# Will this change to a Trainium2 kernel pass its check?

The kernel runs 3 model parts in a row (opt, t5dec, granited) on the 8 cores of one Trainium2 chip. It is written with Tile and Bass and kept as a source tree under src/, which a build step joins into one file. The check builds it, runs it in the instruction-level simulator with the race detector on, and compares the outputs with a reference. The source before the change passes.

## The change

~~~diff
--- a/src/common/vectors.py
+++ b/src/common/vectors.py
@@ -1,10 +1,10 @@
 from src.common.consts import boot, const
 from src.common.kit import BF16, F32, G, J, P
 class ByFeature:
-    def __init__(self, kit, vectors):
-        self.kit, self.count = kit, {name: v.shape[0] for name, v in vectors.items()}
+    def __init__(self, kit, name, vectors, ring):
+        self.kit, self.name, self.count = kit, name, {name: v.shape[0] for name, v in vectors.items()}
         self.rows = J * sum(self.count.values())
-        self.raw = kit.arena.tile("row", [self.rows, 4 * P], BF16, 1)
+        self.raw = kit.arena.place(f"raw_{name}", kit.arena.plan[ring][0], [self.rows, 4 * P], BF16)
         at = 0
         for name, v in vectors.items():
             n = J * self.count[name]
@@ -16,7 +16,7 @@
         cols = self.raw[:].rearrange("n (p g) -> n g p", g=G)
         for g in range(G):
             kit.nc.tensor.transpose(ps[:, g * rows : (g + 1) * rows], cols[:, g, :], kit.ident[:rows, :rows])
-        out = const(kit, "v_features", [P, rows // J, J * G], F32)
+        out = const(kit, f"v_{self.name}", [P, rows // J, J * G], F32)
         kit.nc.vector.tensor_copy(out=out[:].rearrange("p n (j g) -> p (n j) g", g=G), in_=ps[:, : G * rows].rearrange("p (g n) -> p n g", g=G))
         at, parts = 0, {}
         for name, n in self.count.items():
--- a/src/opt/chain.py
+++ b/src/opt/chain.py
@@ -8,18 +8,21 @@
 from src.opt.config import CHUNKS, EPS, LAYERS, SCALE
 class Opt:
     def __init__(self, kit):
-        self.kit, self.xs, self.v, self.done, self.result = kit, None, None, Counter(), {}
+        self.kit, self.xs, self.v, self.done, self.result = kit, None, {}, Counter(), {}
         self.stage = Counter()
         self.hids = Permits(2)
     def own_tokens(self):
-        yield from self.kit.stream.need("optxown")
+        yield from self.kit.stream.need("optown")
         yield lambda: self.done[0, "projected"] > 0
         self.xs = intake.own_tokens(self.kit)
     def take_vectors(self, v):
-        kit, self.v = self.kit, v
+        kit = self.kit
+        self.v |= v
+        if "b_q" not in v:
+            return
         b = const(kit, "o_bq8", [P, LAYERS, 2], F32)
         kit.nc.vector.tensor_scalar(out=b[:], in0=v["b_q"], scalar1=SCALE, scalar2=None, op0=ALU.mult)
-        v["b_q"] = b
+        self.v["b_q"] = b
     def passed(self, l, *names):
         for n in names:
             self.done[l, n] += 1
@@ -45,7 +48,7 @@
             if l:
                 h = yield from self.normed(c, l, "g_a", "b_a")
             else:
-                h = yield from intake.normed(kit, c, lambda: self.v and (self.v["g_a"][:, 0, :], self.v["b_a"][:, 0, :]))
+                h = yield from intake.normed(kit, c, lambda: (self.v["g_a"][:, 0, :], self.v["b_a"][:, 0, :]))
             yield lambda: l == 0 or done[l - 1, "attended"] == CHUNKS
             if c == 0:
                 self.cache = attention.Cache(kit)
--- a/src/opt/intake.py
+++ b/src/opt/intake.py
@@ -5,10 +5,9 @@
 from src.common.weave import Soon
 from src.opt.config import CHUNKS, EPS
 OWN = CHUNKS * CHUNK.n
-STAGED = [("row", 0), ("t_ck", 0), ("t_cv", 0)]
+WARM = 36
 def rows(kit, c):
-    ring, k = STAGED[c]
-    tile = kit.arena.place(f"x_rows{c}", kit.arena.plan[ring][k], [P, D], BF16)
+    tile = kit.boxes.out_tiles[c - 1] if c else kit.arena.place("x_rows0", kit.arena.plan["t_ck"][0], [P, D], BF16)
     src = kit.ins["opt_x"][c * P : (c + 1) * P, :]
     kit.stream.fill(tile, [(tile[:, a : a + D // 2], src[:, a : a + D // 2]) for a in (0, D // 2)])
     return tile
@@ -16,14 +15,10 @@
     raw = kit.arena.place("x_raw", kit.arena.plan["o_hid"][0], [OWN, D], BF16)
     x, pid = kit.ins["opt_x"], kit.nc.sync.partition_id()
     spans = [(0, FIRST, 0), (FIRST, CHUNK.n - FIRST, CORES * FIRST)] + [(c * CHUNK.n, CHUNK.n, c * P) for c in (1, 2)]
-    for at, own, first in spans:
-        kit.nc.sync.dma_start(out=raw[at : at + own, :], in_=x[bass.ds(pid * own + first, own), :])
+    kit.stream.fill(raw, [(raw[at : at + own, :], x[bass.ds(pid * own + first, own), :]) for at, own, first in spans])
     return raw
-def plan(kit, *names):
-    for n in names:
-        kit.stream.plan(f"optx{n}", 0, lambda n=n: own_rows(kit) if n == "own" else rows(kit, n))
 def own_tokens(kit):
-    raw, ps, out = kit.stream.get("optxown"), kit.arena.turn(), []
+    raw, ps, out = kit.stream.get("optown"), kit.arena.turn(), []
     for k, cols in enumerate(by_feature(raw[:])):
         kit.flip(ps[:, k * OWN : (k + 1) * OWN], cols)
     turned = ps[:, : 16 * OWN].rearrange("p (k c i) -> p c k i", c=CHUNKS, i=CHUNK.n)
@@ -32,13 +27,18 @@
         kit.nc.vector.tensor_copy(out=CHUNK.grid(x[:]), in_=turned[:, c])
         out.append(x)
     return out
+def warm(kit):
+    acc = kit.arena.acc()
+    for n in range(WARM):
+        kit.nc.tensor.matmul(acc[:, :P], lhsT=kit.ident[:], rhs=kit.ident[:], start=True, stop=True)
 def normed(kit, c, gain_bias):
     nc, out = kit.nc, kit.boxes.full(c)
     yield from kit.stream.need(f"optx{c}")
     x = kit.stream.get(f"optx{c}")
     norm.rows(kit, x[:], EPS)
     yield Soon(5.5)
-    yield lambda: gain_bias() is not None
+    if not c:
+        warm(kit)
     gain, bias = gain_bias()
     order, cols, slots = kit.ident if c else kit.order_0, by_feature(x[:]), CHUNK.slots(out)
     for first in range(0, len(cols), 4):
--- a/src/opt/weights.py
+++ b/src/opt/weights.py
@@ -1,17 +1,18 @@
 from src.common import vectors
 from src.common.kit import G, J, P
-def features(kit):
-    return {n: kit.ins["opt_" + n] for n in ("g_a", "b_a", "b_o", "g_m", "b_m", "b_down")}
+FIRST_VECTORS = ("g_a", "b_a")
+def features(kit, first):
+    return {n: kit.ins["opt_" + n] for n in (FIRST_VECTORS if first else ("b_o", "g_m", "b_m", "b_down"))}
 def biases(kit):
-    i = kit.ins
-    rows = [i["opt_" + n].rearrange("l (a p) -> (l a) p", p=P) for n in ("b_q", "b_k", "b_v")]
-    parts = [vectors.interleaved(kit, "b_up", i["opt_b_up"]), vectors.transposed(kit, "b_qkv", rows)]
-    yield [next(p) for p in parts]
-    up, cols = [next(p) for p in parts]
-    v = {"b_up": up}
-    for n, name in enumerate(("b_q", "b_k", "b_v")):
-        v[name] = cols[:, 4 * n : 4 * n + 4].rearrange("p (l a) -> p l a", a=2)
-    yield v
+    rows = [kit.ins["opt_" + n].rearrange("l (a p) -> (l a) p", p=P) for n in ("b_q", "b_k", "b_v")]
+    part = vectors.transposed(kit, "b_qkv", rows)
+    yield next(part)
+    cols = next(part)
+    yield {n: cols[:, 4 * a : 4 * a + 4].rearrange("p (l a) -> p l a", a=2) for a, n in enumerate(("b_q", "b_k", "b_v"))}
+def hidden_biases(kit):
+    part = vectors.interleaved(kit, "b_up", kit.ins["opt_b_up"])
+    yield next(part)
+    yield {"b_up": next(part)}
 def by_feature(w):
     return w.rearrange("(j p g) n -> p j (g n)", j=J, g=G)
 def square(kit, w):
--- a/src/schedule.py
+++ b/src/schedule.py
@@ -37,7 +37,7 @@
     def __init__(self, kit):
         self.kit = kit
         consts.identity(kit)
-        self.features = ByFeature(kit, opt_weights.features(kit) | t5_weights.features(kit))
+        self.features = ByFeature(kit, "first", opt_weights.features(kit, True), "x_out")
         self.biases = opt_weights.biases(kit)
         next(self.biases)
         consts.make(kit)
@@ -46,11 +46,13 @@
         self.loads()
     def loads(self):
         kit = self.kit
-        intake.plan(kit, 0)
+        rows = [lambda c=c: kit.stream.plan(f"optx{c}", 0, lambda: intake.rows(kit, c)) for c in range(3)]
+        rows[0]()
         opt_weights.plan_attention(kit, 0, "vk")
-        intake.plan(kit, "own", 1)
+        rows[1]()
         opt_weights.plan_attention(kit, 0, "q")
-        intake.plan(kit, 2)
+        kit.stream.plan("optown", 0, lambda: intake.own_rows(kit))
+        rows[2]()
         opt_weights.plan_attention(kit, 0, "o")
         opt_weights.plan_up(kit, 0)
         kit.stream.plan("slower", 0, kit.stream.slower)
@@ -73,13 +75,19 @@
         for c in (1, 2):
             w.add(lambda c=c: CHUNKS + self.opt.stage[c], self.opt.chain(c))
         w.add(LATE, self.turn_vectors())
-        w.add(LATE, self.opt.own_tokens())
+        w.add(CHUNKS - 1, self.opt.own_tokens())
         w.add(LATE, self.outputs())
         w.run()
     def turn_vectors(self):
-        self.vectors = self.features.turn()
-        yield
-        self.opt.take_vectors(self.vectors | next(self.biases))
+        kit = self.kit
+        yield 1.9
+        self.opt.take_vectors(self.features.turn() | next(self.biases))
+        features = ByFeature(kit, "features", opt_weights.features(kit, False) | t5_weights.features(kit), "x_out")
+        biases = opt_weights.hidden_biases(kit)
+        next(biases)
+        yield 12.0
+        self.vectors = features.turn()
+        self.opt.take_vectors(self.vectors | next(biases))
     def prepare(self):
         kit = self.kit
         yield lambda: self.opt.done[0, "projected"] == 3
~~~

## Review

The change moves the staging of rows 1 and 2 into out tiles, that of row 0 to t_ck, and the raw tiles of ByFeature to the place of the x_out ring. This read of src/schedule.py is to find out in which order the tiles are placed and which process runs when.

~~~text
$ cat -n src/schedule.py | sed -n '1,80p'
1	from contextlib import ExitStack
2	from concourse import mybir
3	from src.common import collect, consts
4	from src.common.arena import Arena
5	from src.common.exchange import Exchange
6	from src.common.groups import CHUNK, FIRST
7	from src.common.kit import CORES, TABLES, P, Kit
8	from src.common.mailbox import Mailboxes
9	from src.common.pipeline import Pipeline
10	from src.common.stream import Stream
11	from src.common.vectors import ByFeature
12	from src.common.weave import Permits, Weaver
13	from src.granited import weights as granite_weights
14	from src.granited.layer import Granite
15	from src.layout import plan
16	from src.opt import intake
17	from src.opt import weights as opt_weights
18	from src.opt.chain import Opt
19	from src.t5dec import weights as t5_weights
20	from src.t5dec.layer import Layer as T5
21	SENDS = 60
22	E = mybir.EngineType
23	BY_HAND = {E.PE, E.Activation, E.DVE, E.Pool}
24	LOADS, CRITICAL, CHUNKS, SOURCE, KEYS, LATE = 0, 1, 10, 15, 16, 20
25	def run(tc, ins, outs):
26	    kit = Kit(tc, ins, outs)
27	    with ExitStack() as stack:
28	        kit.arena = Arena(kit, stack, plan())
29	        kit.boxes = Mailboxes(kit)
30	        kit.exchange = Exchange(kit, stack, kit.boxes.all, SENDS)
31	        kit.weaver, kit.stream, kit.pipeline = Weaver(kit), Stream(kit), Pipeline(kit)
32	        kit.rows, kit.scores = Permits(len(kit.arena.plan["row"])), Permits(2)
33	        stack.enter_context(tc.manual_schedule(engines=BY_HAND))
34	        kit.nc.scalar.preload_act_table_set(TABLES)
35	        Program(kit).run()
36	class Program:
37	    def __init__(self, kit):
38	        self.kit = kit
39	        consts.identity(kit)
40	        self.features = ByFeature(kit, opt_weights.features(kit) | t5_weights.features(kit))
41	        self.biases = opt_weights.biases(kit)
42	        next(self.biases)
43	        consts.make(kit)
44	        consts.masks(kit)
45	        self.opt = Opt(kit)
46	        self.loads()
47	    def loads(self):
48	        kit = self.kit
49	        intake.plan(kit, 0)
50	        opt_weights.plan_attention(kit, 0, "vk")
51	        intake.plan(kit, "own", 1)
52	        opt_weights.plan_attention(kit, 0, "q")
53	        intake.plan(kit, 2)
54	        opt_weights.plan_attention(kit, 0, "o")
55	        opt_weights.plan_up(kit, 0)
56	        kit.stream.plan("slower", 0, kit.stream.slower)
57	        t5_weights.plan_source_weights(kit)
58	        t5_weights.plan_source(kit, 0)
59	        opt_weights.plan_down(kit, 0)
60	        opt_weights.plan_attention(kit, 1, "vkqo")
61	        t5_weights.plan_source(kit, 1)
62	        opt_weights.plan_up(kit, 1)
63	        opt_weights.plan_down(kit, 1)
64	        for q in (2, 3):
65	            t5_weights.plan_source(kit, q)
66	        t5_weights.plan_layer(kit)
67	        granite_weights.plan(kit)
68	    def run(self):
69	        kit, w = self.kit, self.kit.weaver
70	        w.add(LOADS, kit.stream.loader())
71	        w.add(CRITICAL, self.critical())
72	        w.add(SOURCE, self.prepare())
73	        for c in (1, 2):
74	            w.add(lambda c=c: CHUNKS + self.opt.stage[c], self.opt.chain(c))
75	        w.add(LATE, self.turn_vectors())
76	        w.add(LATE, self.opt.own_tokens())
77	        w.add(LATE, self.outputs())
78	        w.run()
79	    def turn_vectors(self):
80	        self.vectors = self.features.turn()
~~~

The lines showed the order: consts.identity, then ByFeature, then biases, then consts.make and masks, then loads; generators are added to the weaver at line 70 on. This read of the rest of src/schedule.py is to find which later steps use self.vectors and the out tiles.

~~~text
$ cat -n src/schedule.py | sed -n '79,150p'
79	    def turn_vectors(self):
80	        self.vectors = self.features.turn()
81	        yield
82	        self.opt.take_vectors(self.vectors | next(self.biases))
83	    def prepare(self):
84	        kit = self.kit
85	        yield lambda: self.opt.done[0, "projected"] == 3
86	        self.t5 = T5(kit, self.vectors)
87	        kit.weaver.add(LATE, self.late_constants())
88	        yield
89	        yield from self.t5.mem.task()
90	    def late_constants(self):
91	        yield 60.0
92	        granite = Granite(self.kit, self.vectors["granite"][:, 0, :])
93	        yield 20.0
94	        granite.make()
95	        self.granite = granite
96	        self.kit.weaver.add(KEYS, self.granite.keys())
97	    def critical(self):
98	        kit, opt = self.kit, self.opt
99	        yield from opt.chain(0)
100	        self.x0 = collect.rounded(kit, CHUNK, opt.result[0], 0)
101	        x = yield from self.t5.task(self.x0, self.leave_attention)
102	        self.x1 = collect.rounded(kit, CHUNK, x, 1)
103	        yield lambda: self.late is not None
104	        kit.stream.extend(kit.arena.plan["w_rest"])
105	        kit.weaver.add(KEYS, self.t5_rows())
106	        yield from self.granite.task(CHUNK.grid(self.x1[:])[:, :, :FIRST], kit.outs[2][:, :])
107	    def leave_attention(self):
108	        assert self.opt.done[1, "attended"] == 3
109	        self.kit.stream.extend(self.kit.arena.plan["w_attention"])
110	    def spans(self, y, box):
111	        n = CORES * FIRST
112	        return [(0, FIRST, y[:n, :], box[:n, :]), (FIRST, CHUNK.n - FIRST, y[n:P, :], box[n:, :])]
113	    def t5_rows(self):
114	        box = self.kit.boxes.out_tiles[1]
115	        yield from collect.send(self.kit, CHUNK, self.x1, self.spans(self.kit.outs[1], box), lambda: self.granite.layer == 0)
116	        yield 8.0
117	        self.granite.own(box[: CORES * FIRST, :])
118	    late = granite = None
119	    def outputs(self):
120	        kit, opt, box, y0 = self.kit, self.opt, self.kit.boxes, self.kit.outs[0]
121	        yield lambda: 0 in opt.result
122	        yield from collect.send(kit, CHUNK, self.x0, self.spans(y0, box.out_tiles[0]))
123	        yield lambda: len(opt.result) == 3
124	        self.late = [collect.rounded(kit, CHUNK, opt.result[c], 1 + c) for c in (1, 2)]
125	        for c in (1, 2):
126	            span = (0, CHUNK.n, y0[c * P : (c + 1) * P, :], box.rows_tiles[c][:])
127	            used, lulls = kit.exchange.used, kit.lulls
128	            lull = lambda: kit.exchange.used > used + 2 and kit.lulls > lulls
129	            yield from collect.send(kit, CHUNK, self.late[c - 1], [span], lull, lambda: kit.exchange.arrived)
~~~

The lines showed prepare passing self.vectors to T5 at line 86 once done of 0 and projected is 3, and box.out_tiles used at lines 114 and 122. This read of src/layout.py is to find the offsets of x_out, t_ck, o_hid and the mailboxes.

~~~text
$ cat -n src/layout.py | sed -n '1,41p'
1	from src.common.consts import CONSTS
2	from src.common.mailbox import BOXES
3	from src.common.stream import SLOT
4	from src.granited.plan import RINGS as GRANITED
5	from src.opt import plan as opt
6	from src.t5dec import plan as t5
7	LIMIT = 212_700
8	KB = 1024
9	SHARED = [
10	    ("row", 4 * KB, 2),
11	    ("x_out", KB // 2, 4),
12	    ("n_sq", KB, 2),
13	    ("n_t", KB, 2),
14	    ("n_stat", 128, 8),
15	    ("n_part", 128, 4),
16	    ("a_stat", 32, 16),
17	]
18	def stack(plan, base, rings):
19	    for name, size, slots in rings:
20	        assert name not in plan and size % 32 == 0, name
21	        plan[name] = [base + k * size for k in range(slots)]
22	        base += size * slots
23	    return base
24	def slots(base, end):
25	    return [base + 2 * SLOT * k for k in range((end - base) // (2 * SLOT))]
26	def plan():
27	    out = {}
28	    boxes = stack(out, 0, CONSTS)
29	    source = stack(out, boxes, BOXES)
30	    shared = stack(out, source, t5.EARLY)
31	    early = stack(out, shared, SHARED)
32	    later = stack(out, early, opt.RINGS)
33	    assert stack(out, out["a_prob"][0], t5.SCORED) <= later
34	    stack(out, later, [("boot", KB // 2, 9)])
35	    tail = stack(out, later, t5.RINGS)
36	    end = stack(out, tail, opt.TAIL)
37	    assert stack(out, tail, GRANITED) <= end
38	    out["w"] = slots(-(-end // 32) * 32, LIMIT)
39	    out["w_attention"] = slots(source, shared) + slots(early, later)
40	    out["w_rest"] = slots(out["w_attention"][-1] + 2 * SLOT, tail)
41	    return out
~~~

This read of src/common/weave.py is to find how a numeric yield, a lambda yield and a Soon yield order the generators.

~~~text
$ cat -n src/common/weave.py | sed -n '1,40p'
1	class Soon(float):
2	    pass
3	class Task:
4	    def __init__(self, gen, rank):
5	        self.gen, self.rank, self.ready, self.cond, self.soon = gen, rank, 0.0, None, False
6	    def runnable(self):
7	        return self.cond is None or self.cond()
8	class Weaver:
9	    def __init__(self, kit):
10	        self.kit, self.now, self.tasks = kit, 0.0, []
11	    def add(self, rank, gen):
12	        task = Task(gen, rank if callable(rank) else lambda: rank)
13	        task.ready = self.now
14	        self.tasks.append(task)
15	    def pick(self):
16	        able = [t for t in self.tasks if t.runnable()]
17	        assert able, f"at {self.now:.0f} us every task waits for another"
18	        self.now = max(self.now, min(t.ready for t in able))
19	        return min((t for t in able if t.ready <= self.now), key=lambda t: (not t.soon, t.rank()))
20	    def run(self):
21	        while self.tasks:
22	            task = self.pick()
23	            before = self.kit.pe
24	            try:
25	                item = next(task.gen)
26	            except StopIteration:
27	                self.tasks.remove(task)
28	                item = None
29	            self.now += self.kit.pe - before
30	            task.soon = isinstance(item, Soon)
31	            task.cond, task.ready = (item, self.now) if callable(item) else (None, self.now + (item or 0.0))
32	class Permits:
33	    def __init__(self, n):
34	        self.open = list(range(n))
35	    def free(self):
36	        return bool(self.open)
37	    def take(self):
38	        return self.open.pop(0)
39	    def give(self, k):
40	        self.open.append(k)
~~~

This read of src/common/stream.py is to find what need, get, plan and fill do, and on which queue fill issues its transfers.

~~~text
$ cat -n src/common/stream.py | sed -n '1,74p'
1	import math
2	from src.common.kit import BF16, P
3	SLOT = 4096
4	PARTS = 4
5	class Stream:
6	    def __init__(self, kit):
7	        self.kit = kit
8	        self.offsets = kit.arena.plan["w"]
9	        self.open, self.held, self.views, self.tiles, self.due = list(range(len(self.offsets))), {}, {}, {}, {}
10	        self.lanes = [kit.tc.alloc_semaphore(f"lane{n}") for n in range(3)]
11	        self.loads, self.clock, self.queue = 0, 0.0, []
12	        self.run, self.pace = 512, 3.6
13	        self.stores, self.finished = [], False
14	    def plan(self, name, slots, load):
15	        self.queue.append((name, slots, load))
16	    def slower(self):
17	        self.lanes, self.run, self.pace = self.lanes[:2], 256, 4.8
18	    def loader(self):
19	        while self.queue:
20	            name, slots, load = self.queue.pop(0)
21	            if slots:
22	                yield lambda: len(self.open) >= slots
23	            self.name, self.tiles[name] = name, []
24	            self.views[name] = load()
25	            self.due[name] = self.clock
26	            yield
27	        self.finished = True
28	        for out, box in self.stores:
29	            self.kit.nc.sync.dma_start(out=out, in_=box)
30	    def store(self, out, box):
31	        if self.finished:
32	            self.kit.nc.sync.dma_start(out=out, in_=box)
33	        else:
34	            self.stores.append((out, box))
35	    def need(self, *names):
36	        yield lambda: all(n in self.views for n in names)
37	        yield max(0.0, max(self.due[n] for n in names) - self.kit.weaver.now)
38	    def get(self, name):
39	        return self.views[name]
40	    def free(self, *names):
41	        for n in names:
42	            self.open += self.held.pop(n)
43	            del self.views[n]
44	    def extend(self, offsets):
45	        self.open += range(len(self.offsets), len(self.offsets) + len(offsets))
46	        self.offsets = self.offsets + offsets
47	    def slot(self):
48	        k = self.open.pop(0)
49	        self.held.setdefault(self.name, []).append(k)
50	        self.tiles[self.name].append(self.kit.arena.place(f"w{k}", self.offsets[k], [P, SLOT], BF16))
51	        return self.tiles[self.name][-1]
52	    def fill(self, tile, moves):
53	        sync = self.kit.nc.sync
54	        lane = self.lanes[self.loads % len(self.lanes)]
55	        self.loads += 1
56	        size = sum(math.prod(src.shape) for _, src in moves) / (P * SLOT)
57	        self.clock = max(self.clock, self.kit.weaver.now) + self.pace * size
58	        with self.kit.tc.tile_critical(name=f"load{self.loads}", done={(lane, 16 * len(moves)): [tile]}):
59	            for out, src in moves:
60	                sync.dma_start(out=out, in_=src).then_inc(lane, 16)
61	    def flat(self, src):
62	        n, tile = src.shape[1], self.slot()
63	        ways = max(1, min(4, n // self.run))
64	        runs = [t.rearrange("p (r n) -> p r n", n=n if ways == 1 else self.run) for t in (tile[:, :n], src)]
65	        self.fill(tile, [[r[:, a::ways, :] for r in runs] for a in range(ways)])
66	        return tile[:, :n]
67	    def blocks(self, src):
68	        _, a, n = src.shape
69	        tile = self.slot()
70	        view = tile[:, : a * n].rearrange("p (a n) -> p a n", n=n)
71	        runs = [(at, min(at + self.run, n)) for at in range(0, n, self.run)]
72	        step = a if len(runs) > 1 else -(-a // PARTS)
73	        self.fill(tile, [[t[:, b : b + step, at:end] for t in (view, src)] for at, end in runs for b in range(0, a, step)])
74	        return view
~~~

This read of src/opt/chain.py is to find when self.v is first read and which keys each reader needs.

~~~text
$ cat -n src/opt/chain.py | sed -n '1,74p'
1	from collections import Counter
2	from src.common import norm, residual
3	from src.common.consts import const
4	from src.common.groups import CHUNK
5	from src.common.kit import ALU, BF16, F32, P
6	from src.common.weave import Permits
7	from src.opt import attention, ffn, intake, weights
8	from src.opt.config import CHUNKS, EPS, LAYERS, SCALE
9	class Opt:
10	    def __init__(self, kit):
11	        self.kit, self.xs, self.v, self.done, self.result = kit, None, None, Counter(), {}
12	        self.stage = Counter()
13	        self.hids = Permits(2)
14	    def own_tokens(self):
15	        yield from self.kit.stream.need("optxown")
16	        yield lambda: self.done[0, "projected"] > 0
17	        self.xs = intake.own_tokens(self.kit)
18	    def take_vectors(self, v):
19	        kit, self.v = self.kit, v
20	        b = const(kit, "o_bq8", [P, LAYERS, 2], F32)
21	        kit.nc.vector.tensor_scalar(out=b[:], in0=v["b_q"], scalar1=SCALE, scalar2=None, op0=ALU.mult)
22	        v["b_q"] = b
23	    def passed(self, l, *names):
24	        for n in names:
25	            self.done[l, n] += 1
26	            if self.done[l, n] == CHUNKS:
27	                self.kit.stream.free(f"opt{l}{n}")
28	    def normed(self, c, l, gain, bias):
29	        h = self.kit.arena.tile("h_own", [P, CHUNK.width], BF16, c)
30	        pair = lambda: (self.v[gain][:, l, :], self.v[bias][:, l, :])
31	        yield from norm.layer_norm(self.kit, CHUNK, self.xs[c][:], pair, EPS, h[:], c)
32	        return (yield from residual.share(self.kit, CHUNK, h, c))
33	    def added(self, c, l, step, bias, m, name):
34	        kit, tiles = self.kit, range(m.shape[1])
35	        yield lambda: self.xs is not None
36	        new = residual.own(kit, CHUNK, 2 * c + step)
37	        residual.add_bias(kit, CHUNK, self.xs[c], self.v[bias][:, l, :], new)
38	        reads = [m, *kit.stream.tiles[name]]
39	        rows = yield from residual.send_sums(kit, CHUNK, [m[:, a, :] for a in tiles], kit.stream.get(name), reads, c)
40	        self.stage[c] += 1
41	        self.xs[c] = residual.fold(kit, CHUNK, rows, new, new)
42	    def chain(self, c):
43	        kit, s, done = self.kit, self.kit.stream, self.done
44	        for l in range(LAYERS):
45	            if l:
46	                h = yield from self.normed(c, l, "g_a", "b_a")
47	            else:
48	                h = yield from intake.normed(kit, c, lambda: self.v and (self.v["g_a"][:, 0, :], self.v["b_a"][:, 0, :]))
49	            yield lambda: l == 0 or done[l - 1, "attended"] == CHUNKS
50	            if c == 0:
51	                self.cache = attention.Cache(kit)
52	            names = [f"opt{l}{n}" for n in "qkv"]
53	            yield from s.need(*names)
54	            bias = {n: self.v[n][:, l, :] for n in ("b_q", "b_k", "b_v")}
55	            q = yield from attention.project(kit, h, c, [s.get(n) for n in names], bias, self.cache)
56	            done[l, "projected"] += 1
57	            self.passed(l, *"qkv")
58	            yield lambda: done[l, "projected"] > c
59	            mix = yield from attention.mix(kit, q, c, self.cache)
60	            done[l, "attended"] += 1
61	            yield from s.need(f"opt{l}o")
62	            yield from self.added(c, l, 1, "b_o", mix, f"opt{l}o")
63	            self.passed(l, "o")
64	            h = yield from self.normed(c, l, "g_m", "b_m")
65	            yield from s.need(f"opt{l}up")
66	            yield self.hids.free
67	            slot = self.hids.take()
68	            hid = yield from ffn.hidden(kit, h, s.get(f"opt{l}up"), self.v["b_up"][:, l, :], slot)
69	            self.passed(l, "up")
70	            yield from s.need(f"opt{l}down")
71	            yield from self.added(c, l, 0, "b_down", hid, f"opt{l}down")
72	            self.hids.give(slot)
73	            self.passed(l, "down")
74	        self.result[c] = self.xs[c]
~~~

src/layout.py line 34 puts boot at later, where line 35 also starts t5.RINGS, and the change moves x_rows0 to t_ck. This read of src/t5dec/plan.py is to find where t_ck lies against the nine boot slots.

~~~text
$ cat -n src/t5dec/plan.py | sed -n '1,16p'
1	EARLY = [
2	    ("t_ck", 4096, 1),
3	    ("t_cv", 4096, 1),
4	]
5	RINGS = [
6	    ("t_q", 512, 1),
7	    ("t_kv", 1024, 1),
8	    ("t_v", 512, 1),
9	    ("t_mix", 512, 1),
10	    ("t_hid", 1280, 1),
11	    ("t_gate", 512, 2),
12	]
13	SCORED = [
14	    ("t_prob", 2048, 2),
15	    ("t_turned", 2048, 2),
16	]
~~~

src/t5dec/plan.py put t_ck in EARLY, away from boot. The raw tiles of ByFeature move to the x_out ring, four slots of 512 bytes at src/layout.py line 11. This grep over src is to find each user of x_out, row, t_ck, t_cv, o_hid and out_tiles.

~~~text
$ grep -rnE 'x_out|"row"|t_ck|t_cv|o_hid|out_tiles|box_out|kit\.rows|n_sq|"n_t"' src
src/schedule.py:32:        kit.rows, kit.scores = Permits(len(kit.arena.plan["row"])), Permits(2)
src/schedule.py:114:        box = self.kit.boxes.out_tiles[1]
src/schedule.py:122:        yield from collect.send(kit, CHUNK, self.x0, self.spans(y0, box.out_tiles[0]))
src/common/norm.py:18:    sq = kit.arena.tile("n_sq", [P, grp.width], F32)
src/common/norm.py:24:    squares = arena.place("n_squares", arena.plan["n_sq"][0], [P, D], BF16)
src/common/norm.py:48:    t = arena.tile("n_t", [P, grp.width], F32)
src/common/norm.py:58:    t = kit.arena.tile("n_t", [P, grp.width], F32)
src/common/mailbox.py:3:BOXES = [("box_rows", 4096, 3), ("box_full", 4096, 3), ("box_hidden", 2048, 1), ("box_out", 4096, 2)]
src/common/mailbox.py:10:        self.out_tiles = [tile("box_out", 2048) for _ in range(2)]
src/common/mailbox.py:11:        self.all = [t[:] for t in (*self.rows_tiles, *self.full_tiles, self.hidden_tile, *self.out_tiles)]
src/common/vectors.py:7:        self.raw = kit.arena.tile("row", [self.rows, 4 * P], BF16, 1)
src/common/collect.py:3:    x16 = kit.arena.tile("x_out", [P, grp.width], BF16, k)
src/common/collect.py:8:    yield kit.rows.free
src/common/collect.py:9:    slot = kit.rows.take()
src/common/collect.py:10:    rows = arena.tile("row", [grp.n, 2048], BF16, slot)
src/common/collect.py:25:    kit.rows.give(slot)
src/common/residual.py:8:    yield kit.rows.free
src/common/residual.py:9:    k = kit.rows.take()
src/common/residual.py:10:    y = arena.tile("row", [grp.total, 2048], BF16, k)
src/common/residual.py:18:    kit.rows.give(k)
src/t5dec/plan.py:2:    ("t_ck", 4096, 1),
src/t5dec/plan.py:3:    ("t_cv", 4096, 1),
src/t5dec/memory.py:7:        self.k = kit.arena.tile("t_ck", [P, 2, CORES * P], BF16)
src/t5dec/memory.py:8:        self.v = kit.arena.tile("t_cv", [P, CORES, COLS], BF16)
src/t5dec/memory.py:35:                yield kit.rows.free
src/t5dec/memory.py:36:                slot = kit.rows.take()
src/t5dec/memory.py:37:                mem = kit.arena.tile("row", [P, KT, P], BF16, slot)
src/t5dec/memory.py:42:                kit.rows.give(slot)
src/layout.py:10:    ("row", 4 * KB, 2),
src/layout.py:11:    ("x_out", KB // 2, 4),
src/layout.py:12:    ("n_sq", KB, 2),
src/layout.py:13:    ("n_t", KB, 2),
src/opt/intake.py:8:STAGED = [("row", 0), ("t_ck", 0), ("t_cv", 0)]
src/opt/intake.py:16:    raw = kit.arena.place("x_raw", kit.arena.plan["o_hid"][0], [OWN, D], BF16)
src/opt/plan.py:11:    ("o_hid", 2048, 2),
src/opt/ffn.py:8:    hid = arena.tile("o_hid", [P, HT, P], BF16, slot)
~~~

Open hazards include lane counts, box_out writes by peers and missing keys of self.v. box_out tiles belong to kit.boxes.all, which goes to Exchange at src/schedule.py line 30. This read of src/common/exchange.py is to find how remote writes to those boxes are ordered.

~~~text
$ cat -n src/common/exchange.py | sed -n '1,22p'
1	from concourse import mybir
2	from src.common.kit import CORES
3	GROUP = [list(range(CORES))]
4	TO_SLOTS = "R p f -> S p R f"
5	ROWS = "R (S i) f -> S (R i) f"
6	AFTER = mybir.DependencyInfo(mybir.DependencyClass.Sync, mybir.DependencyReason.DATA)
7	class Exchange:
8	    def __init__(self, kit, stack, boxes, sends):
9	        self.kit, self.used, self.arrived = kit, 0, None
10	        self.cc = stack.enter_context(kit.tc.collective(replica_groups=GROUP, shared_outs=boxes, sems=sends))
11	    def send(self, out, mine, after=None, **pattern):
12	        sem = self.cc.sems[self.used]
13	        self.used += 1
14	        inc = self.cc.remote_dma_broadcast_einops(out, mine, remote_sem=sem, **pattern)
15	        if after is not None:
16	            self.kit.tc.add_manual_dep(self.cc.last_trigger.ins, after.ins.name, AFTER, reason="the mailbox's last reader")
17	        self.arrived = self.cc.wait_inc(sem, inc, acquire=[out])
18	        return self.arrived
19	    def gather(self, out, mine, pattern=TO_SLOTS, after=None):
20	        return self.send(out, mine, after, repeat=pattern)
21	    def scatter(self, out, mine, pattern=ROWS):
22	        return self.send(out, mine, rearrange=pattern)
~~~

src/schedule.py uses box.out_tiles at lines 114 and 122. This read of src/common/collect.py is to find what guards a peer's write to box_out and which tiles stand between.

~~~text
$ cat -n src/common/collect.py | sed -n '1,25p'
1	from src.common.kit import BF16, G, J, P
2	def rounded(kit, grp, x, k):
3	    x16 = kit.arena.tile("x_out", [P, grp.width], BF16, k)
4	    kit.nc.vector.tensor_copy(out=x16[:], in_=x[:])
5	    return x16
6	def send(kit, grp, x16, spans, when=None, after=None):
7	    arena = kit.arena
8	    yield kit.rows.free
9	    slot = kit.rows.take()
10	    rows = arena.tile("row", [grp.n, 2048], BF16, slot)
11	    dst = rows[:].rearrange("i (j p g) -> i j g p", j=J, g=G)
12	    own = grp.grid(x16[:])
13	    for half in range(2):
14	        ps = arena.turn()
15	        for a in range(8):
16	            kit.flip(ps[: grp.n, a * P : (a + 1) * P], own[:, 8 * half + a, :])
17	        for a in range(2):
18	            kit.evac(dst[:, 2 * half + a], ps[: grp.n, a * 512 : (a + 1) * 512].rearrange("i (g p) -> i g p", g=G))
19	        yield 3.0
20	    if when:
21	        yield when
22	    for first, n, out, box in spans:
23	        kit.exchange.gather(box, rows[first : first + n, :], "R i f -> S (R i) f", after and after())
24	        kit.stream.store(out, box)
25	    kit.rows.give(slot)
~~~

src/common/collect.py gathers into the box it is given; src/schedule.py gives it out_tiles[0] for x0, the opt result of chunk 0, and out_tiles[1] for x1, the t5dec result. This grep over docs is to find the rules for done, registers inside a section and shared_outs.

~~~text
$ grep -rnE 'done=|shared_outs|partition_id|mailbox' docs
(library or docs, not printed)
~~~

The grep pointed to docs/trainium-docs/programming-models/02-tile.md lines 87 and 118 to 160. This read is to find how values under done count and what a section's registers need.

~~~text
$ cat -n docs/trainium-docs/programming-models/02-tile.md | sed -n '114,168p'
(library or docs, not printed)
~~~

Lines 147 to 157 of docs/trainium-docs/programming-models/02-tile.md held no rule on registers. Register offsets inside the own_rows section remain open. Does the changed kernel pass?

## Verdict

1. The change loads x_rows1 and x_rows2 into box_out, x_rows0 into t_ck, splits the feature vectors, puts own_rows under fill and adds warm matmuls.
2. Peers write box_out through collect.py line 23, after opt.result[0] exists. Chain line 49 needs all three layer-0 chunks attended before layer-1 projection, so each core's PE emits its reads of x_rows first; fold of line 41 then needs every core's layer-1 sums. Likely ordered.
3. t_ck is in EARLY, away from boot. Its next user, memory.py line 7, likely comes with T5, after projected is 3.
4. raw at x_out covers 4 * 128 * 2 = 1024 of 4 * 512 = 2048 bytes; n_squares starts after it. rounded comes later.
5. Missing keys: turn_vectors runs at 1.9, chain 0 reads g_a at 1.8 + 5.5 = 7.3. The rest comes at 1.9 + 12.0 = 13.9, likely before q arrives and before chunk 2 is projected.
6. Lanes: for sections with done=, the Tile page, lines 147 and 157, counts a listed value from the entry of the section and makes an increment of a listed semaphore wait for the whole count of the section before it.
7. Open: register offsets in own_rows' section and local writes to shared_outs after the collective's entry. Both are likely supported, so passing weighs most.

Forecast: passes.

## The check

~~~text
tile_stack_opt_t5dec_granited.py: 44 modules, 1748 lines
Relative error of output 0 in the simulator: 5.108e-03
Relative error of output 1 in the simulator: 6.655e-03
Relative error of output 2 in the simulator: 7.549e-03
1 passed
~~~

## What the pass rests on

The check answered that the changed kernel passes with 1 passed. src/common/mailbox.py holds several box tiles that peers write. This grep over lib/concourse/tile.py is to find where the collective states what shared_outs and acquire order between cores.

~~~text
$ grep -rnE 'shared_outs|def wait_inc|def collective|acquire' lib/concourse/tile.py
(library or docs, not printed)
~~~

The grep pointed to lib/concourse/tile.py lines 629 to 760 for the class and wait_inc. This read of its docstring is to find whether a sender waits for a peer's readers of the same box, or whether the kernel has to order that.

~~~text
$ cat -n lib/concourse/tile.py | sed -n '612,690p'
(library or docs, not printed)
~~~

The same grep pointed to line 2266 of lib/concourse/tile.py for the definition of collective. This read is to find what the entry handshake waits for.

~~~text
$ cat -n lib/concourse/tile.py | sed -n '2266,2340p'
(library or docs, not printed)
~~~

The question is whether box_out, written by peers only after opt.result, is what keeps the staged rows safe, compared with box_rows.

The choice of box_out likely guards x_rows1 and x_rows2. A peer writes box_out after opt.result of chunk 0, whose layer-1 folds need sums that each core sends after its own reads of the staged rows. box_rows 0 lacks that history: it receives the scatter of chunk 0 in layer 0, likely the first send of the kernel. A fast core should then overwrite x_rows1 on another core with no order against the load, norm.rows and the matmuls there.

~~~diff
--- a/src/opt/intake.py
+++ b/src/opt/intake.py
@@ -7,7 +7,7 @@
 OWN = CHUNKS * CHUNK.n
 WARM = 36
 def rows(kit, c):
-    tile = kit.boxes.out_tiles[c - 1] if c else kit.arena.place("x_rows0", kit.arena.plan["t_ck"][0], [P, D], BF16)
+    tile = kit.boxes.rows_tiles[c - 1] if c else kit.arena.place("x_rows0", kit.arena.plan["t_ck"][0], [P, D], BF16)
     src = kit.ins["opt_x"][c * P : (c + 1) * P, :]
     kit.stream.fill(tile, [(tile[:, a : a + D // 2], src[:, a : a + D // 2]) for a in (0, D // 2)])
     return tile
~~~

Data race: the race detector should report a RaceCondition on box_rows0 between a peer's scatter and the local load, the norm.rows writes or the matmul reads of x_rows1.

~~~text
tile_stack_opt_t5dec_granited.py: 44 modules, 1748 lines
E   concourse.bass_interp.WorkerRaceCondition: Worker process crashed during simulation: 1 (exit code 1), 2 (exit code 1), 3 (exit code 1), 4 (exit code 1), 5 (exit code 1), 6 (exit code 1), 7 (exit code 1), 8 (exit code 1)
E   Worker 1 raised bass_rust.RaceCondition: Multi-core race on box_rows0_100: prior op issued by core 0, current op issued by core 1 (detected on core 0)
E   WRITE(box_rows0_100) without proper synchronization with prior op READ(box_rows0_100) which is core 0 Activation instruction #27, but this WRITE is only synchronized with core 0 Activation instructions through #0.
E   Prior Instruction I-400 : ACT Activation wait:S[lane0]>=64 out=[dt.bfloat16@n_squares_399_set:[[2048, 128], [1, 2048]], dt.float32@n_stat2_398_set+1:[[4, 128], [1, 1]]] in=[dt.bfloat16@box_rows0_100_set:[[2048, 128], [1, 2048]], 0, 1, 0] func=ActivationFunctionType.Square  update:S[Activation_88]++1 layer=timed_kernel
E   Current Instruction I-844 :  PL RemoteDMABroadcastHostgenTriggerAnt wait:S[monotonic_255]>=R[Pool_monotonic_255_cnt] out=[dt.bfloat16@box_rows0_100_set:[[2048, 128], [1, 2048]]] in=[dt.bfloat16@row0_807_set:[[2048, 128], [1, 2048]]] contiguous_bytes=4096 remote_sem=101 remote_sem_name=collective_0_88 local_sem_update=SyncUpdate(sync_type='semaphore', id=180, ant_name='DMAHOSTGEN1_88', update_mode='sem-add-imm', update_value=16, update_reg=None) src_stride_d=4194304 src_stride_i=262144 src_stride_j=0 dst_stride_s=4194304 dst_stride_i=262144 dst_stride_j=0 dim_i=16 dim_j=1 dst_shared=False cce=0 cce_dtype=0 replica_group_size=8 port_peer_only=False  layer=timed_kernel
E   Prior READ AP: PhysicalAccessPattern(ap=[[2048, 128], [1, 2048]], offset=0, dtype=dt.bfloat16, dynamic_ap_info=None, memref='box_rows0_100', memsetref='box_rows0_100_set', shape_register=None, bass_ap=None)
E   Current WRITE AP: PhysicalAccessPattern(ap=[[2048, 16], [1, 2048]], offset=32768, dtype=dt.bfloat16, dynamic_ap_info=None, memref='box_rows0_100', memsetref='box_rows0_100_set', shape_register=None, bass_ap=None)
E   Shadow view of prior READ:214
E   Shadow view of current WRITE:611
E   Prior Instruction Traceback:
E     File "test_sim_stack_opt_t5dec_granited.py", line 1161, in test_tile_stack_opt_t5dec_granited
E       _rtest()
E     File "test_sim_stack_opt_t5dec_granited.py", line 867, in test_tile_stack_opt_t5dec_granited
E       _ret = tile_stack_opt_t5dec_granited_kernel(tc, ins, outs)
E     File "src/main.py:6, in tile_stack_opt_t5dec_granited_kernel
E       schedule__run(tc, ins, outs)
E     File "src/schedule.py:35, in schedule__run
E       schedule__Program(kit).run()
E     File "src/schedule.py:80, in run
E       w.run()
E     File "src/common/weave.py:25, in run
E       item = next(task.gen)
E     File "src/opt/chain.py:51, in chain
E       h = yield from opt_intake__normed(kit, c, lambda: (self.v["g_a"][:, 0, :], self.v["b_a"][:, 0, :]))
E     File "src/opt/intake.py:38, in opt_intake__normed
E       common_norm__rows(kit, x[:], opt_config__EPS)
E     File "src/common/norm.py:25, in common_norm__rows
E       nc.scalar.activation(out=squares[:], in_=x, func=common_kit__ACT.Square, accum_out=st[:, 1:2])
E   Current Instruction Traceback:
E     File "test_sim_stack_opt_t5dec_granited.py", line 1161, in test_tile_stack_opt_t5dec_granited
E       _rtest()
E     File "test_sim_stack_opt_t5dec_granited.py", line 867, in test_tile_stack_opt_t5dec_granited
E       _ret = tile_stack_opt_t5dec_granited_kernel(tc, ins, outs)
E     File "src/main.py:6, in tile_stack_opt_t5dec_granited_kernel
E       schedule__run(tc, ins, outs)
E     File "src/schedule.py:35, in schedule__run
E       schedule__Program(kit).run()
E     File "src/schedule.py:80, in run
E       w.run()
E     File "src/common/weave.py:25, in run
...
E       trigger = self.tc.nc.gpsimd.remote_dma_broadcast_einops(
E     File "concourse/bass.py", line 830, in remote_dma_broadcast_einops
E   (The other workers' errors are in this exception's `raised`, and on stderr.)
1 failed
~~~

## Why

The change stages x_rows1 and x_rows2 in the two box_out tiles. src/schedule.py line 121 holds the send of x0 until opt.result[0] exists; x1 follows later. Before that, src/opt/chain.py line 49 holds chunk 0's layer-1 projection until all three chunks have attended in layer 0, and lines 39 and 41 exchange and fold its layer-1 sums.

With only the tile choice changed to box_rows, the run failed with a RaceCondition on box_rows0: core 1's remote write was not synchronized with core 0's Activation read, the Square in norm.rows. This bears out the tile choice; the runs do not isolate which exchange orders box_out, nor the split vectors, lanes or warm matmuls.

In these runs, rows staged outside the boxes or in box_out, written by peers after opt.result[0], held, while x_rows1 staged in box_rows0 raced with a peer's write.

Read before the verdict: src/schedule.py:1-80, src/schedule.py:79-150, src/layout.py:1-41, src/common/weave.py:1-40, src/common/stream.py:1-74, src/opt/chain.py:1-74, src/t5dec/plan.py:1-16, src/common/exchange.py:1-22, src/common/collect.py:1-25, docs/trainium-docs/programming-models/02-tile.md:114-168.
